# Will this change to a Trainium2 kernel pass its check?

The kernel runs 3 model parts in a row (ditxl, bertb, codegen350) on the 8 cores of one Trainium2 chip. It is written with Tile and Bass and kept as a source tree under src/, which a build step joins into one file. The check builds it, runs it in the instruction-level simulator with the race detector on, and compares the outputs with a reference. The source before the change passes.

## The change

~~~diff
--- a/src/bertb/config.py
+++ b/src/bertb/config.py
@@ -8,6 +8,6 @@
     return rank if rank < 6 else rank - 6
 B_V, B_O, G_A, B_A, B_DOWN, G_M, B_M, B_Q, B_K = 0, 6, 12, 18, 24, 30, 36, 42, 44
 C_GA, C_BA, C_UP, C_DOWN, ROWS = 46, 54, 62, 66, 74
-BROWS, WQKV, WO = 20, 22, 25
-WUP, WDN = (26, 27, 28, 29), (30, 31, 32, 36)
+BROWS, WQKV, WO = 18, 20, 23
+WUP, WDN = (26, 28, 29, 30), (31, 32, 33, 35)
 
--- a/src/codegen350/config.py
+++ b/src/codegen350/config.py
@@ -5,5 +5,5 @@
 EPS = 1e-5
 PIECE = 24
 GROUP = 8
-KEYS, WO, WQKV, VALUES, WUP, WDN = (35, 37, 33, 34), 38, 39, (42, 43, 44, 45), 46, 47
+KEYS, WO, WQKV, VALUES, WUP, WDN = (27, 34, 24, 25), 39, 36, (42, 43, 44, 45), 40, 41
 
--- a/src/codegen350/plan.py
+++ b/src/codegen350/plan.py
@@ -17,8 +17,9 @@
     return run(
         at,
         ("c_ya", [128, 8, XC, 48], BF, "boproj", "cqkv"), *((f"c_v{i}", CACHE, BF, "boproj", "cattn") for i in range(4)),
-        ("c_wqkv", [128, 3, KC, 128], BF, "boproj", "cqkv"),
     )
+def wqkv(at):
+    return run(at, ("c_wqkv", [128, 3, KC, 128], BF, "bup", "cqkv"))
 def wo(at):
     return run(at, ("c_wo", [128, D], BF, "boproj", "cout"))
 def weights(at):
--- a/src/common/sems.py
+++ b/src/common/sems.py
@@ -1,6 +1,6 @@
 from src.common.stream import NAMES as STREAM
 DITXL = (
-    "rows_m rows_1 rows_d co_pe co_dve md_pe md_act md_dve md_h md_ha x_m1 x_m2 sd_pe sd_dve sd_act x_st ln_nm ln_ev ln_evd ln_tp qk_pe qk_act qk_dve qv_pe qv_act qt_pe qt_act qt_dve own_pe own_dve "
+    "w_q w_v b1_pe b1_dve rows_m rows_1 rows_d co_pe co_dve md_pe md_act md_dve md_h md_ha x_m1 x_m2 sd_pe sd_dve sd_act x_st ln_nm ln_ev ln_evd ln_tp qk_pe qk_act qk_dve qv_pe qv_act qt_pe qt_act qt_dve own_pe own_dve "
     "x_mix0 x_mix1 op_pe op_dve op_act x_h2_00 x_h2_01 x_h2_02 x_h2_10 x_h2_11 x_h2_12 up_pe up_act dn_pe dn_dve "
     "x_ff_00 x_ff_01 x_ff_02 x_ff_10 x_ff_11 x_ff_12 rd_pe rd_dve "
     "ro_pe ro_act x_y0_0 x_y0_1"
@@ -11,5 +11,5 @@
 CODEGEN350 = (
     "rows_c cr_pe cr_dve ck_pe ck_act ck_dve x_hand_c cl_pe cl_dve cl_act cq_pe cq_dve cq_act cs_pe cs_dve cs_act cf_pe cf_act cf_dve x_part x_out"
 ).split()
-NAMES = ["su_pool", "su_fix", "hf_dve", "end", "sent", "sent_ff", "sent0", "own0", "sent1", "own1", "at_pe", "at_max", "at_row", "at_exp", "at_pv", "at_mix", *DITXL, *BERTB, *CODEGEN350, *STREAM]
+NAMES = ["su_pool", "su_fix", "end", "sent", "sent_ff", "sent0", "own0", "sent1", "own1", "at_pe", "at_max", "at_row", "at_exp", "at_pv", "at_mix", *DITXL, *BERTB, *CODEGEN350, *STREAM]
 
--- a/src/ditxl/columns.py
+++ b/src/ditxl/columns.py
@@ -1,6 +1,14 @@
 from src.common.kernel import ALU, BF
 from src.ditxl import config as c
 from src.ditxl.load import ROW_DMAS
+def first_biases(k, bank):
+    t, s = k.t, k.s
+    k.pe.wait_ge(s.rows_1, 16)
+    ps = k.bank(bank, dt=BF)[:, : c.M1]
+    k.pe.transpose(ps, t.d_rows1[:], t.ident[: c.M1, : c.M1]).then_inc(s.b1_pe, 1)
+    k.dve.wait_ge(s.b1_pe, 1)
+    k.dve.tensor_scalar(t.d_b1[:, 9:18], ps[:, 9:18], 1.0, None, ALU.add)
+    k.dve.tensor_copy(t.d_b1[:, 0:9], ps[:, 0:9]).then_inc(s.b1_dve, 1)
 def columns(k, bank):
     t, s = k.t, k.s
     k.pe.wait_ge(s.rows_d, 16 * ROW_DMAS)
--- a/src/ditxl/config.py
+++ b/src/ditxl/config.py
@@ -11,5 +11,5 @@
 AUG = 96
 M1, M2 = 18, 36
 B_MOD, B_O, B_DOWN, B_V, B_UP, B_Q, B_K, ROWS = 0, 36, 45, 54, 63, 68, 70, 72
-XO, WM1, X, WQ, WK, WV, WM2, WO, WUP, WDN, LOADS = 0, 2, 4, 10, 11, 12, 13, 15, 17, 18, 20
+XO, WM1, X, WK, WM2, WO, WUP, WDN, LOADS = 0, 2, 4, 10, 11, 13, 15, 16, 18
 
--- a/src/ditxl/heads.py
+++ b/src/ditxl/heads.py
@@ -1,25 +1,35 @@
 from src.common import attn
 from src.ditxl import config as c
-from src.ditxl import mod, qkv
+from src.ditxl import columns, mod, qkv
 def heads(k):
     t = k.t
     zero = dict(pe=0, max=0, row=0, exp=0, pv=0, mix=0)
     return attn.Heads(c.NT, c.E, c.AUG, c.SCALE, (0, 2, 6), (4, 5), (t.d_qT0, t.d_qT1), (t.d_kT0, t.d_kT1), t.d_vA, t.d_pT, t.d_nmax, t.d_rec, t.d_mix, zero)
 def run(k):
     a, s, pe = heads(k), k.s, k.pe
+    tile = lambda i: (attn.s_tile(k, a, 0, i), attn.maximum(k, a, 0, i))
+    bank = a.o_banks[1]
     qkv.tokens(k)
+    columns.columns(k, 4)
+    columns.second_biases(k)
+    qkv.turn(k, 0)
+    pe.wait_ge(s.co_dve, 1)
     qkv.v(k, 0)
-    qkv.turn(k, 0)
+    pe.wait_ge(s.qt_act, 1)
+    pe.wait_ge(s.qt_dve, 1)
+    tile(0)
+    qkv.turn(k, 1)
     qkv.v(k, 1)
-    qkv.turn(k, 1)
-    pe.wait_ge(s.qt_act, 1)
-    for i in range(c.NT):
-        if i < 3:
-            pe.wait_ge((s.qt_dve, s.qt_act, s.qt_dve)[i], (1, 2, 2)[i])
-        attn.s_tile(k, a, 0, i), attn.maximum(k, a, 0, i)
+    pe.wait_ge(s.qt_act, 2)
+    tile(1)
+    pe.wait_ge(s.qt_dve, 2)
+    tile(2)
     pe.wait_ge(s.qv_act, 2)
-    bank = a.o_banks[1]
-    attn.second_half(k, a, [
-        lambda: mod.second_sums(k, bank, 0, 18), lambda: mod.second_sums(k, bank, 18, 36), lambda: mod.second_rest(k, bank),
-        lambda: None, lambda: mod.second_rows(k, bank)])
+    mod.second_sums(k, bank)
+    tile(3)
+    mod.second_rest(k, bank)
+    tile(4)
+    mod.second_rows(k, bank)
+    tile(5)
+    attn.second_half(k, a)
 
--- a/src/ditxl/ln1.py
+++ b/src/ditxl/ln1.py
@@ -16,9 +16,9 @@
     if j >= 2:
         pe.wait_ge(s.ln_ev, j - 1)
         pe.wait_ge(s.ln_evd, j - 1)
-    slot, xh = k.bank(3 * (j % 2), 3), t.d_xh[:, j % 3, :].rearrange("n (p f) -> n p f", f=c.KC)
+    slot, xh = k.bank(3 * (j % 2), 3), t.d_xh[:, j % 3, :]
     for f in range(c.KC):
-        last = pe.matmul(slot[:, 128 * f : 128 * f + 128], xh[:, :, f], t.ident[:], start=True, stop=True)
+        last = pe.matmul(slot[:, 128 * f : 128 * f + 128], xh[:, 128 * f : 128 * f + 128], t.ident[:], start=True, stop=True)
     last.then_inc(s.ln_tp, 1)
 def empty(k, j):
     t, s, act, dve = k.t, k.s, k.act, k.dve
--- a/src/ditxl/load.py
+++ b/src/ditxl/load.py
@@ -1,11 +1,14 @@
 from src.common.stream import issue, issue_by_rank
 from src.ditxl import config as c
-def early_rows(k):
+def early(k):
     t, act, g = k.t, k.act, lambda n: k.ins["ditxl_" + n]
+    kp = lambda w: w.rearrange("(k p) n -> p k n", p=128)
     act.wait_ge(k.s.su_pool, 1)
     act.dma_start(t.d_cond[0:1, :], g("cond")[:, 0:128]).then_inc(k.s.rows_m, 16)
     act.dma_start(t.d_cond[1:2, :16], g("cond")[:, 128:144]).then_inc(k.s.rows_m, 16)
-    act.dma_start(t.d_bm1[:], g("b_mod")[0 : 2 * c.D].rearrange("(m p k) -> p m k", m=2, k=c.KC)).then_inc(k.s.rows_1, 16)
+    act.dma_start(t.d_rows1[:], g("b_mod")[0 : 2 * c.D].rearrange("(n p) -> n p", p=128)).then_inc(k.s.rows_1, 16)
+    act.dma_start(t.d_wqkv[:, 0], kp(g("w_q"))).then_inc(k.s.w_q, 16)
+    k.pool.dma_start(t.d_wqkv[:, 2], kp(g("w_v"))).then_inc(k.s.w_v, 16)
 def rows(k):
     t, sp, g = k.t, k.sp, lambda n: k.ins["ditxl_" + n]
     sp.wait_ge(k.s.su_pool, 2)
@@ -27,7 +30,7 @@
     issue_by_rank(k, c.XO, 2, lambda r: [(t.d_xo[c.L * h : c.L * (h + 1), :], xr[r, h]) for h in range(2)])
     issue(k, c.WM1, [(t.d_wm1[:], wm[0:128, :one]), (t.d_wm1b[:], wm[128:144, :one])])
     issue(k, c.X, [(t.d_x[:, j, :], x[:, j, :]) for j in range(c.NT)])
-    issue(k, c.WQ, [(t.d_wqkv[:, i], g("w_" + n).rearrange("(p k) n -> p k n", k=c.KC)) for i, n in enumerate("qkv")])
+    issue(k, c.WK, [(t.d_wqkv[:, 1], g("w_k").rearrange("(k p) n -> p k n", p=128))])
 def second(k):
     t, g = k.t, lambda n: k.ins["ditxl_" + n]
     kp = lambda w: w.rearrange("(k p) n -> p k n", p=128)
--- a/src/ditxl/mod.py
+++ b/src/ditxl/mod.py
@@ -1,5 +1,5 @@
 from src.common import exchange
-from src.common.kernel import ACT, ALU, AX, BF
+from src.common.kernel import ACT, ALU, BF
 from src.common.setup import IDENT
 from src.common.stream import RING
 from src.ditxl import config as c
@@ -18,16 +18,12 @@
     k.dve.wait_ge(s.md_dve, 2)
     k.dve.wait_ge(s.md_act, 1)
     k.dve.scalar_tensor_tensor(t.d_silu[:], t.d_th[:], 1.0, t.d_half[:], ALU.add, ALU.mult).then_inc(s.md_dve, 1)
-def sender_sums(k):
-    k.dve.wait_ge(k.s.su_pool, IDENT + 1)
-    for m in range(2):
-        k.dve.reduce_sum(k.t.half16[:, m : m + 1], k.t.ident_f[:16, 8 * m : 8 * m + 8], axis=AX.X).then_inc(k.s.hf_dve, 1)
-def sums(k, ps, w, blocks, load, first):
+def sums(k, ps, w, blocks, load):
     t, s, pe = k.t, k.s, k.pe
     pe.wait_ge(k.ring[load % RING], 16 * (load // RING + 1))
     pe.wait_ge(s.md_dve, 3)
     for b in blocks:
-        pe.matmul(ps[:, b : b + 1], w[:, 128 * b : 128 * b + 128], t.d_silu[:, 0:1], start=first and b == blocks[0], stop=False, skip_group_check=True)
+        pe.matmul(ps[:, b : b + 1], w[:, 128 * b : 128 * b + 128], t.d_silu[:, 0:1], start=b == 0, stop=False, skip_group_check=True)
 def rest(k, ps, w, n, load, mine, pe_at):
     t, s, pe, dve = k.t, k.s, k.pe, k.dve
     pe.wait_ge(k.ring[load % RING], 16 * (load // RING + 1))
@@ -44,28 +40,27 @@
     dve.wait_ge(s.md_pe, pe_at + 2)
     dve.tensor_copy(out[:], ps[:n, :128]).then_inc(s.md_dve, 1)
     k.pool.wait_ge(s.md_dve, dve_at + 2)
+def total(k, bank, n, every, sem, dve_at):
+    t, s, pe = k.t, k.s, k.pe
+    pe.wait_ge(sem, exchange.RECV)
+    pe.wait_ge(s.md_dve, dve_at + 2)
+    for r in range(8):
+        last = pe.matmul(k.bank(bank)[:, :n], every[:, r, :], t.ident_f[:n, :n], start=r == 0, stop=r == 7)
+    last.then_inc(s.md_pe, 1)
 def first(k, bank):
-    t = k.t
-    ps = k.bank(bank)
-    sums(k, ps, t.d_wm1, range(c.M1), c.WM1, True)
+    t, ps = k.t, k.bank(bank)
+    sums(k, ps, t.d_wm1, range(c.M1), c.WM1)
     rest(k, ps, t.d_wm1b, c.M1, c.WM1 + 1, t.d_m1, 1)
     rows(k, ps, c.M1, t.d_m1, t.d_m1r, 1, 3)
-    exchange.gather(k, t.d_m1a[:].rearrange("q (f n) -> q f n", n=128), t.d_m1r[:], k.s.x_m1, "R (m f) n -> S (m R) f n", m=2)
+    exchange.gather(k, t.d_m1a[:], t.d_m1r[:], k.s.x_m1, "R b f -> S b R f")
 def first_total(k, bank):
-    t, s, pe, dve = k.t, k.s, k.pe, k.dve
-    pe.wait_ge(s.x_m1, exchange.RECV)
-    pe.wait_ge(s.md_dve, 5)
-    pe.wait_ge(s.hf_dve, 2)
-    ps = k.bank(bank)[:, : c.M1]
-    parts = t.d_m1a[:].rearrange("q (p j) -> q p j", j=c.KC)
-    for j in range(c.KC):
-        last = pe.matmul(ps[:, 2 * j : 2 * j + 2], parts[:, :, j], t.half16[:], start=True, stop=True)
-    last.then_inc(s.md_pe, 1)
-    v = ps.rearrange("p (j m) -> p j m", m=2)
+    t, s, dve = k.t, k.s, k.dve
+    total(k, bank, c.M1, t.d_m1a, s.x_m1, 3)
+    ps = k.bank(bank)
     dve.wait_ge(s.md_pe, 4)
-    dve.wait_ge(s.rows_1, 16)
-    dve.tensor_add(t.d_sh1[:], v[:, :, 0], t.d_bm1[:, 0, :]).then_inc(s.md_dve, 1)
-    dve.scalar_tensor_tensor(t.d_sc1[:], v[:, :, 1], 1.0, t.d_bm1[:, 1, :], ALU.add, ALU.add).then_inc(s.md_dve, 1)
+    dve.wait_ge(s.b1_dve, 1)
+    dve.tensor_add(t.d_sh1[:], ps[:, 0:9], t.d_b1[:, 0:9]).then_inc(s.md_dve, 1)
+    dve.tensor_add(t.d_sc1[:], ps[:, 9:18], t.d_b1[:, 9:18]).then_inc(s.md_dve, 1)
 def apply_first(k):
     t, s, dve, act = k.t, k.s, k.dve, k.act
     dve.wait_ge(s.md_dve, 7)
@@ -80,8 +75,8 @@
             act.activation(t.d_hT[:, j, :], t.d_xT[:, j, :], ACT.Identity, bias=sh, scale=sc).then_inc(s.md_ha, 1)
         else:
             dve.tensor_scalar(t.d_hT[:, j, :], t.d_xT[:, j, :], sc, sh, ALU.mult, ALU.add).then_inc(s.md_h, 1)
-def second_sums(k, bank, b0, b1):
-    sums(k, k.bank(bank), k.t.d_wm2, range(b0, b1), c.WM2, b0 == 0)
+def second_sums(k, bank):
+    sums(k, k.bank(bank), k.t.d_wm2, range(c.M2), c.WM2)
 def second_rest(k, bank):
     rest(k, k.bank(bank), k.t.d_wm2b, c.M2, c.WM2 + 1, k.t.d_m2, 4)
 def second_rows(k, bank):
@@ -89,12 +84,8 @@
     rows(k, k.bank(bank), c.M2, t.d_m2, t.d_m2r, 4, 7)
     exchange.gather(k, t.d_m2a[:], t.d_m2r[:], k.s.x_m2, "R b f -> S b R f")
 def second_total(k, bank):
-    t, s, pe, dve = k.t, k.s, k.pe, k.dve
-    pe.wait_ge(s.x_m2, exchange.RECV)
-    pe.wait_ge(s.md_dve, 9)
-    for r in range(8):
-        last = pe.matmul(k.bank(bank)[:, : c.M2], t.d_m2a[:, r, :], t.ident_f[: c.M2, : c.M2], start=r == 0, stop=r == 7)
-    last.then_inc(s.md_pe, 1)
+    t, s, dve = k.t, k.s, k.dve
+    total(k, bank, c.M2, t.d_m2a, s.x_m2, 7)
     b = t.d_cols
     dve.wait_ge(s.md_pe, 7)
     dve.wait_ge(s.co_dve, 3)
--- a/src/ditxl/plan.py
+++ b/src/ditxl/plan.py
@@ -7,7 +7,7 @@
     return run(
         at,
         ("d_rows", [ROWS, 128], BF, "load", "ln1"), ("d_cols", [128, ROWS], F32, "ln1", "nout"), ("d_bm", [128, M2], F32, "ln1", "attn"),
-        ("d_bm1", [128, 2, KC], BF, "load", "ln1"), ("d_cond", [2, 128], BF, "load", "ln1"), ("d_cc", [128, 2], F32, "ln1", "ln1"),
+        ("d_rows1", [M1, 128], BF, "load", "ln1"), ("d_b1", [128, M1], F32, "ln1", "ln1"), ("d_cond", [2, 128], BF, "load", "ln1"), ("d_cc", [128, 2], F32, "ln1", "ln1"),
         ("d_th", [128, 2], F32, "ln1", "ln1"), ("d_half", [128, 2], F32, "ln1", "ln1"), ("d_silu", [128, 2], BF, "ln1", "attn"),
         ("d_m1", [128, M1], F32, "ln1", "ln1"), ("d_m1r", [M1, 128], F32, "ln1", "ln1"),
         ("d_sh1", col, F32, "ln1", "qkv"), ("d_sc1", col, F32, "ln1", "qkv"),
@@ -39,7 +39,7 @@
         ("d_xb", ch, F32, "attn", f), ("d_mT", ch, BF, f, f), ("d_rb", ch, BF, f, f), ("d_c", ch, BF, f, f),
         ("d_sq", ch, BF, f, f), ("d_rstd", [128, 2, L], F32, f, f), ("d_t", ch, BF, f, f),
     )
-    blocks, _ = run(mid, ("d_m1a", [16, D], F32, "load", "ln1"), ("d_m2a", [M2, 8, 128], F32, "load", "attn"))
+    blocks, _ = run(mid, ("d_m1a", [M1, 8, 128], F32, "load", "ln1"), ("d_m2a", [M2, 8, 128], F32, "load", "attn"))
     last, end = run(
         mid,
         ("d_h2", ch, BF, f, "upn"), ("d_out", [L, 2, D], BF, "upn", "nout"), ("d_r", ch, F32, f, "nout"), ("d_y", ch, BF, "dnc", "boproj"),
--- a/src/ditxl/qkv.py
+++ b/src/ditxl/qkv.py
@@ -15,8 +15,8 @@
 FIXED = 7
 def tokens(k):
     t, s, pe = k.t, k.s, k.pe
-    for i in (c.WQ, c.WK):
-        pe.wait_ge(k.ring[i % RING], 16 * (i // RING + 1))
+    pe.wait_ge(s.w_q, 16)
+    pe.wait_ge(k.ring[c.WK % RING], 16 * (c.WK // RING + 1))
     for j in range(c.KC):
         pe.wait_ge((s.md_h, s.md_h, s.md_ha)[j % 3], (2 * (j // 3) + 1, 2 * (j // 3) + 2, j // 3 + 1)[j % 3])
         for n in range(c.NT):
@@ -31,7 +31,7 @@
 def v(k, u):
     t, s, pe, act = k.t, k.s, k.pe, k.act
     if u == 0:
-        pe.wait_ge(k.ring[c.WV % RING], 16 * (c.WV // RING + 1))
+        pe.wait_ge(s.w_v, 16)
         act.wait_ge(s.su_fix, FIXED)
     ps = k.bank(V_BANK[u])
     for i in range(3):
--- a/src/plan.py
+++ b/src/plan.py
@@ -7,7 +7,7 @@
 f, z = "load", "cout"
 CONST, at = run(
     0,
-    ("ident", [128, 128], BF, f, z), ("ones", [128, 128], BF, f, z), ("ident_f", [128, 128], F32, f, z), ("half16", [16, 2], F32, f, z), ("eps6", [128, 1], F32, f, z), ("eps5", [128, 1], F32, f, z),
+    ("ident", [128, 128], BF, f, z), ("ones", [128, 128], BF, f, z), ("ident_f", [128, 128], F32, f, z), ("eps6", [128, 1], F32, f, z), ("eps5", [128, 1], F32, f, z),
 )
 D_COLS, at = d.columns(at)
 B_COLS, at = b.columns(at)
@@ -27,15 +27,16 @@
 ROWS, FIRST_AT = d.rows(ROWS_AT)
 B_ACTS, acts_end = b.acts(ROWS_AT)
 B_FIRST, k2_at = b.first(FIRST_AT)
+C_WQKV, _ = c.wqkv(FIRST_AT)
 C_ACTS, c_acts_end = c.acts(FIRST_AT + 13824)
-K2, k3_at = c.key(k2_at, 2, "oproj")
-K3, end = c.key(k3_at, 3, "oproj")
+K2, k3_at = c.key(k2_at, 2, "load")
+K3, end = c.key(k3_at, 3, "load")
 PLAN = CONST + D_COLS + B_COLS + C_CONSTS + EARLY + D_FF + B_FF + C_VALUES + C_WEIGHTS + MIDDLE + B_OVER_WO + B_OVER_FF
-PLAN += C_WO + ROWS + B_ACTS + B_FIRST + C_ACTS + K0 + K1 + K2 + K3
+PLAN += C_WQKV + C_WO + ROWS + B_ACTS + B_FIRST + C_ACTS + K0 + K1 + K2 + K3
 FREE = END - BASE - end
 assert values_end <= b_ff_at and k0_end <= MIDDLE_AT and weights_end <= k0_at and over_wo_end <= ff_at and wo_end <= ROWS_AT
 assert c_acts_end <= k2_at and acts_end <= FIRST_AT, (c_acts_end - k2_at, acts_end - FIRST_AT)
 assert FREE >= 0, FREE
 BEFORE = ("c_row", "c_cs", "c_one", "c_csc", "c_swap")
-LAST = {n for n, *_ in C_CONSTS + C_VALUES + C_WEIGHTS + C_WO + C_ACTS + K0 + K1 + K2 + K3 if n not in BEFORE} | {"ident", "ones", "eps5", "b_cols"}
+LAST = {n for n, *_ in C_CONSTS + C_VALUES + C_WEIGHTS + C_WO + C_WQKV + C_ACTS + K0 + K1 + K2 + K3 if n not in BEFORE} | {"ident", "ones", "eps5", "b_cols"}
 
--- a/src/schedule.py
+++ b/src/schedule.py
@@ -14,23 +14,20 @@
 def start(k):
     k.act.preload_act_table_set("exp_and_others")
     setup.constants(k)
+    load.early(k)
     qkv.fixed(k)
-    load.early_rows(k)
-    mod.sender_sums(k)
     stats.own(k, 6)
     mod.silu(k, 7)
     k.act.preload_act_table_set("natural_log_exp_and_others")
+    columns.first_biases(k, 5)
     mod.first(k, 7)
-    columns.columns(k, 4)
-    columns.second_biases(k)
     stats.columns(k, 6)
     for j in range(7):
         if j < 6:
             ln1.scale(k, j), ln1.turn(k, j)
         if j:
             ln1.empty(k, j - 1)
-        if j == 2:
-            mod.first_total(k, 7)
+    mod.first_total(k, 7)
     mod.apply_first(k)
 def ditxl(k):
     heads.run(k)
--- a/src/stream_order.py
+++ b/src/stream_order.py
@@ -10,28 +10,27 @@
     b.rows(k)
     b.first(k)
     g.rows(k)
-    b.up(k, 0)
+    g.keys(k, 2), g.keys(k, 3)
     wait(s.x_mix0, RECV)
     wait(s.at_pv, 2)
+    b.up(k, 0), g.keys(k, 0)
+    wait(s.x_h2_02, RECV)
     b.up(k, 1), b.up(k, 2)
-    wait(s.x_h2_02, RECV)
-    b.up(k, 3), b.down(k, 0)
     wait(s.x_hand1, RECV)
     wait(s.op_pe, 10)
-    b.down(k, 1), b.down(k, 2), g.keys(k, 2), g.keys(k, 3), g.keys(k, 0)
+    b.up(k, 3), b.down(k, 0), b.down(k, 1), b.down(k, 2)
     wait(s.x_bmix, RECV)
     wait(s.up_pe, 10)
     wait(s.dn_pe, 18)
-    b.down(k, 3)
-    g.keys(k, 1), g.out(k)
+    g.keys(k, 1), b.down(k, 3)
+    wait(s.bo_pe, 3)
+    g.qkv(k), g.out(k)
+    wait(s.bu_pe, 3)
+    g.ff(k)
     wait(s.rd_pe, 6)
     wait(s.sent_ff, 96)
-    g.qkv(k)
     g.values(k, 0), g.values(k, 1)
 def in_codegen(k):
-    s, wait = k.s, k.sp.wait_ge
-    wait(s.x_hand_c, RECV)
+    k.sp.wait_ge(k.s.x_hand_c, RECV)
     g.values(k, 2), g.values(k, 3)
-    wait(s.bu_pe, 3)
-    g.ff(k)
 
~~~

## Review

The change moves loads, slots and lifetimes across ditxl, bertb and codegen350. What does src/plan.py place where, and which regions does the new C_WQKV start at FIRST_AT overlap?

~~~text
$ cat -n src/plan.py | sed -n '1,60p'
1	from concourse import mybir
2	from src.common.arena import BASE, END, run
3	from src.bertb import plan as b
4	from src.codegen350 import plan as c
5	from src.ditxl import plan as d
6	BF, F32 = mybir.dt.bfloat16, mybir.dt.float32
7	f, z = "load", "cout"
8	CONST, at = run(
9	    0,
10	    ("ident", [128, 128], BF, f, z), ("ones", [128, 128], BF, f, z), ("ident_f", [128, 128], F32, f, z), ("half16", [16, 2], F32, f, z), ("eps6", [128, 1], F32, f, z), ("eps5", [128, 1], F32, f, z),
11	)
12	D_COLS, at = d.columns(at)
13	B_COLS, at = b.columns(at)
14	C_CONSTS, EARLY_AT = c.consts(at)
15	EARLY, MIDDLE_AT = d.early(EARLY_AT)
16	D_FF, b_ff_at = d.ff(EARLY_AT)
17	B_FF, k0_at = b.ff(b_ff_at)
18	K0, k0_end = c.key(k0_at, 0, "oproj")
19	C_VALUES, values_end = c.values(EARLY_AT)
20	C_WEIGHTS, weights_end = c.weights(b_ff_at)
21	MIDDLE, ROWS_AT = d.middle(MIDDLE_AT)
22	ff_at = MIDDLE_AT + 20736
23	B_OVER_WO, over_wo_end = b.over_wo(MIDDLE_AT)
24	B_OVER_FF, k1_at = b.over_ff(ff_at)
25	K1, wo_at = c.key(k1_at, 1, "boproj")
26	C_WO, wo_end = c.wo(wo_at)
27	ROWS, FIRST_AT = d.rows(ROWS_AT)
28	B_ACTS, acts_end = b.acts(ROWS_AT)
29	B_FIRST, k2_at = b.first(FIRST_AT)
30	C_ACTS, c_acts_end = c.acts(FIRST_AT + 13824)
31	K2, k3_at = c.key(k2_at, 2, "oproj")
32	K3, end = c.key(k3_at, 3, "oproj")
33	PLAN = CONST + D_COLS + B_COLS + C_CONSTS + EARLY + D_FF + B_FF + C_VALUES + C_WEIGHTS + MIDDLE + B_OVER_WO + B_OVER_FF
34	PLAN += C_WO + ROWS + B_ACTS + B_FIRST + C_ACTS + K0 + K1 + K2 + K3
35	FREE = END - BASE - end
36	assert values_end <= b_ff_at and k0_end <= MIDDLE_AT and weights_end <= k0_at and over_wo_end <= ff_at and wo_end <= ROWS_AT
37	assert c_acts_end <= k2_at and acts_end <= FIRST_AT, (c_acts_end - k2_at, acts_end - FIRST_AT)
38	assert FREE >= 0, FREE
39	BEFORE = ("c_row", "c_cs", "c_one", "c_csc", "c_swap")
40	LAST = {n for n, *_ in C_CONSTS + C_VALUES + C_WEIGHTS + C_WO + C_ACTS + K0 + K1 + K2 + K3 if n not in BEFORE} | {"ident", "ones", "eps5", "b_cols"}
~~~

Placement in src/plan.py uses bertb runs. Which bertb tiles lie in which run, and until which phase?

~~~text
$ grep -rnE . src/bertb/plan.py
1:from concourse import mybir
2:from src.common.arena import run
3:from src.bertb.config import D, E, FF, HC, KC, L, NT, ROWS, T
4:BF, F32 = mybir.dt.bfloat16, mybir.dt.float32
5:def columns(at):
6:    return run(at, ("b_rows", [ROWS, 128], BF, "load", "qkv"), ("b_cols", [128, ROWS], F32, "qkv", "cout"), ("b_up", [HC, 128], BF, "load", "bup"))
7:UP, DN = [128, KC, 768], [128, 6, D]
8:def first(at):
9:    return run(
10:        at,
11:        ("b_wqkv", [128, 3, KC, 128], BF, "load", "bqkv"), ("b_wo", [128, KC, D], BF, "load", "boproj"), ("b_pT", [128, 2, NT, T], BF, "battn", "battn"),
12:        ("b_wup0", UP, BF, "load", "bup"), ("b_wup1", UP, BF, "load", "bup"),
13:    )
14:def ff(at):
15:    return run(at, ("b_wup2", UP, BF, "oproj", "bup"), ("b_wup3", UP, BF, "oproj", "bup"), ("b_wdn0", DN, BF, "oproj", "bdn"))
16:def over_wo(at):
17:    return run(at, ("b_wdn1", DN, BF, "upc", "bdn"), ("b_wdn2", DN, BF, "upc", "bdn"), ("b_out", [L, D], BF, "bout", "bout"))
18:def over_ff(at):
19:    return run(at, ("b_wdn3", DN, BF, "boproj", "bdn"), ("b_hid", [128, HC, L], BF, "bup", "bdn"), ("b_x1b", [128, KC, L], F32, "boproj", "bdn"))
20:def acts(at):
21:    ch = [128, KC, L]
22:    return run(
23:        at,
24:        ("b_xa", [128, 8, KC, L], BF, "upc", "bqkv"),
25:        *((f"b_{n}{h}", [128, T], BF, "upc", "battn") for n in ("qT", "kT") for h in range(2)),
26:        ("b_vT", [128, T], BF, "bqkv", "bqkv"), ("b_vA", [128, NT, 2, E + 1], BF, "upc", "battn"),
27:        ("b_nmax", [128, 2 * NT], BF, "battn", "battn"), ("b_rec", [128, NT, 1], F32, "battn", "battn"),
28:        ("b_mix", [128, NT, 128], BF, "battn", "battn"), ("b_mr", [L, 8, 128], BF, "upc", "boproj"), ("b_mT", ch, BF, "boproj", "boproj"),
29:        ("b_xb", ch, F32, "bqkv", "boproj"), ("b_r", ch, F32, "boproj", "bdn"), ("b_rb", ch, BF, "boproj", "bdn"), ("b_c", ch, BF, "boproj", "bdn"),
30:        ("b_sq", ch, BF, "boproj", "bdn"), ("b_rstd", [128, L], F32, "boproj", "bdn"), ("b_t", ch, BF, "boproj", "bdn"),
31:        ("b_x1", ch, BF, "boproj", "bdn"), ("b_y", ch, BF, "bdn", "bout"),
32:    )
~~~

The diff edits the start phase in src/schedule.py. What is the order of phases in start there?

~~~text
$ grep -rnE . src/schedule.py
1:from concourse import mybir
2:from src.bertb import ff, qkv as bqkv
3:from src.bertb import heads as bheads
4:from src.bertb import oproj as boproj
5:from src.bertb import out as bout
6:from src.codegen350 import ff as cff
7:from src.codegen350 import keys, rot, scores
8:from src.codegen350 import qkv as cqkv
9:from src import stream_order as stream
10:from src.plan import LAST
11:from src.common import exchange, setup
12:from src.ditxl import columns, down, heads, ln1, load, mod, oproj, out, own, qkv, stats, up
13:BF = mybir.dt.bfloat16
14:def start(k):
15:    k.act.preload_act_table_set("exp_and_others")
16:    setup.constants(k)
17:    qkv.fixed(k)
18:    load.early_rows(k)
19:    mod.sender_sums(k)
20:    stats.own(k, 6)
21:    mod.silu(k, 7)
22:    k.act.preload_act_table_set("natural_log_exp_and_others")
23:    mod.first(k, 7)
24:    columns.columns(k, 4)
25:    columns.second_biases(k)
26:    stats.columns(k, 6)
27:    for j in range(7):
28:        if j < 6:
29:            ln1.scale(k, j), ln1.turn(k, j)
30:        if j:
31:            ln1.empty(k, j - 1)
32:        if j == 2:
33:            mod.first_total(k, 7)
34:    mod.apply_first(k)
35:def ditxl(k):
36:    heads.run(k)
37:    mod.second_total(k, 0)
38:    oproj.send_mix(k)
39:    own.own_rows(k, 2)
40:    bqkv.columns(k, 6)
(118 lines in all)
~~~

The diff changes waits in src/ditxl/qkv.py. What do tokens, turn, v and fixed do, with which banks and semaphores?

~~~text
$ cat -n src/ditxl/qkv.py | sed -n '1,80p'
1	from src.common.kernel import ACT, ALU
2	from src.common.stream import RING
3	from src.ditxl import config as c
4	TILE_BANK = (6, 7, 0, 1, 2, 3)
5	V_BANK = (4, 5)
6	TURN_BANK = ((6, 0), (2, 6))
7	def fixed(k):
8	    t, s, pool = k.t, k.s, k.pool
9	    todo = [(t.d_vA[:, :, :, c.E : c.E + 1], 1.0)] + [(v[64:128, :], 0.0) for v in (t.d_qT0, t.d_kT0, t.d_qT1, t.d_kT1)]
10	    todo += [(v[c.AUG : c.AUG + 1, :], 1.0) for v in (t.d_kT0, t.d_kT1)]
11	    pool.wait_ge(s.su_pool, 9)
12	    for i, (out, value) in enumerate(todo):
13	        pool.wait_ge(s.su_fix, i)
14	        pool.memset(out, value).then_inc(s.su_fix, 1)
15	FIXED = 7
16	def tokens(k):
17	    t, s, pe = k.t, k.s, k.pe
18	    for i in (c.WQ, c.WK):
19	        pe.wait_ge(k.ring[i % RING], 16 * (i // RING + 1))
20	    for j in range(c.KC):
21	        pe.wait_ge((s.md_h, s.md_h, s.md_ha)[j % 3], (2 * (j // 3) + 1, 2 * (j // 3) + 2, j // 3 + 1)[j % 3])
22	        for n in range(c.NT):
23	            last = pe.matmul(k.bank(TILE_BANK[n])[:, :288], t.d_hT[:, j, 128 * n : 128 * n + 128], t.d_wqkv[:, 0:2, j, :], start=j == 0, stop=j == c.KC - 1)
24	            if j == c.KC - 1:
25	                last.then_inc(s.qk_pe, 1)
26	    for n in range(c.NT):
27	        engine, done = ((k.act, s.qk_act), (k.dve, s.qk_dve))[n % 2]
28	        engine.wait_ge(s.qk_pe, n + 1)
29	        src = k.bank(TILE_BANK[n])[:, :288]
30	        (engine.copy(t.d_qk[:, n, :], src) if engine is k.act else engine.tensor_copy(t.d_qk[:, n, :], src)).then_inc(done, 1)
31	def v(k, u):
32	    t, s, pe, act = k.t, k.s, k.pe, k.act
33	    if u == 0:
34	        pe.wait_ge(k.ring[c.WV % RING], 16 * (c.WV // RING + 1))
35	        act.wait_ge(s.su_fix, FIXED)
36	    ps = k.bank(V_BANK[u])
37	    for i in range(3):
38	        for j in range(c.KC):
39	            n = 128 * (3 * u + i)
40	            last = pe.matmul(ps[:, 144 * i : 144 * i + 144], t.d_hT[:, j, n : n + 128], t.d_wqkv[:, 2, j, :], start=j == 0, stop=j == c.KC - 1)
41	    last.then_inc(s.qv_pe, 1)
42	    act.wait_ge(s.qv_pe, u + 1)
43	    act.copy(t.d_vA[:, 3 * u : 3 * u + 3, :, : c.E], ps[:, :432].rearrange("p (i h e) -> p i h e", i=3, h=2)).then_inc(s.qv_act, 1)
44	def turn(k, h):
45	    t, s, pe, act, dve = k.t, k.s, k.pe, k.act, k.dve
46	    pe.wait_ge(s.qk_act, 3)
47	    pe.wait_ge(s.qk_dve, 3)
48	    if h == 1:
49	        pe.wait_ge(s.qt_act, 1)
50	    for i in range(2):
51	        ps = k.bank(TURN_BANK[h][i], 2)
52	        for n in range(c.NT):
53	            at = 144 * i + c.E * h
54	            last = pe.matmul(ps[: c.E, 128 * n : 128 * n + 128], t.d_qk[:, n, at : at + c.E], t.ident[:], start=True, stop=True)
55	        last.then_inc(s.qt_pe, 1)
56	    q, kk = (t.d_qT0, t.d_qT1)[h], (t.d_kT0, t.d_kT1)[h]
57	    col = lambda at: t.d_cols[: c.E, at + h : at + h + 1]
58	    act.wait_ge(s.qt_pe, 2 * h + 1)
59	    act.activation(q[: c.E, :], k.bank(TURN_BANK[h][0], 2)[: c.E, : c.T], ACT.Identity, bias=col(c.B_Q)).then_inc(s.qt_act, 1)
60	    if h == 0:
61	        dve.wait_ge(s.su_fix, FIXED)
62	    dve.wait_ge(s.qt_pe, 2 * h + 2)
63	    dve.tensor_scalar(kk[: c.E, :], k.bank(TURN_BANK[h][1], 2)[: c.E, : c.T], col(c.B_K), None, ALU.add).then_inc(s.qt_dve, 1)
~~~

The diff edits src/ditxl/mod.py. What are the old bodies, including the md_dve and md_pe counts?

~~~text
$ cat -n src/ditxl/mod.py | sed -n '1,80p'
1	from src.common import exchange
2	from src.common.kernel import ACT, ALU, AX, BF
3	from src.common.setup import IDENT
4	from src.common.stream import RING
5	from src.ditxl import config as c
6	def silu(k, bank):
7	    t, s = k.t, k.s
8	    k.pe.wait_ge(s.su_pool, IDENT)
9	    k.pe.wait_ge(s.rows_m, 32)
10	    ps = k.bank(bank, dt=BF)[:, :2]
11	    k.pe.transpose(ps, t.d_cond[:], t.ident[:2, :2]).then_inc(s.md_pe, 1)
12	    k.dve.wait_ge(s.md_pe, 1)
13	    k.dve.tensor_copy(t.d_cc[:], ps).then_inc(s.md_dve, 1)
14	    k.act.wait_ge(s.md_dve, 1)
15	    k.act.activation(t.d_th[:], t.d_cc[:], ACT.Tanh, scale=0.5).then_inc(s.md_act, 1)
16	    k.dve.wait_ge(s.md_dve, 1)
17	    k.dve.tensor_scalar(t.d_half[:], t.d_cc[:], 0.5, None, ALU.mult).then_inc(s.md_dve, 1)
18	    k.dve.wait_ge(s.md_dve, 2)
19	    k.dve.wait_ge(s.md_act, 1)
20	    k.dve.scalar_tensor_tensor(t.d_silu[:], t.d_th[:], 1.0, t.d_half[:], ALU.add, ALU.mult).then_inc(s.md_dve, 1)
21	def sender_sums(k):
22	    k.dve.wait_ge(k.s.su_pool, IDENT + 1)
23	    for m in range(2):
24	        k.dve.reduce_sum(k.t.half16[:, m : m + 1], k.t.ident_f[:16, 8 * m : 8 * m + 8], axis=AX.X).then_inc(k.s.hf_dve, 1)
25	def sums(k, ps, w, blocks, load, first):
26	    t, s, pe = k.t, k.s, k.pe
27	    pe.wait_ge(k.ring[load % RING], 16 * (load // RING + 1))
28	    pe.wait_ge(s.md_dve, 3)
29	    for b in blocks:
30	        pe.matmul(ps[:, b : b + 1], w[:, 128 * b : 128 * b + 128], t.d_silu[:, 0:1], start=first and b == blocks[0], stop=False, skip_group_check=True)
31	def rest(k, ps, w, n, load, mine, pe_at):
32	    t, s, pe, dve = k.t, k.s, k.pe, k.dve
33	    pe.wait_ge(k.ring[load % RING], 16 * (load // RING + 1))
34	    for b in range(n):
35	        last = pe.matmul(ps[:, b : b + 1], w[:, 128 * b : 128 * b + 128], t.d_silu[:16, 1:2], start=False, stop=True, skip_group_check=True)
36	    last.then_inc(s.md_pe, 1)
37	    dve.wait_ge(s.md_pe, pe_at + 1)
38	    dve.tensor_copy(mine[:], ps[:, :n]).then_inc(s.md_dve, 1)
39	def rows(k, ps, n, mine, out, pe_at, dve_at):
40	    t, s, pe, dve = k.t, k.s, k.pe, k.dve
41	    pe.wait_ge(s.md_dve, dve_at + 1)
42	    pe.wait_ge(s.su_pool, IDENT + 1)
43	    pe.matmul(ps[:n, :128], mine[:], t.ident_f[:], start=True, stop=True).then_inc(s.md_pe, 1)
44	    dve.wait_ge(s.md_pe, pe_at + 2)
45	    dve.tensor_copy(out[:], ps[:n, :128]).then_inc(s.md_dve, 1)
46	    k.pool.wait_ge(s.md_dve, dve_at + 2)
47	def first(k, bank):
48	    t = k.t
49	    ps = k.bank(bank)
50	    sums(k, ps, t.d_wm1, range(c.M1), c.WM1, True)
51	    rest(k, ps, t.d_wm1b, c.M1, c.WM1 + 1, t.d_m1, 1)
52	    rows(k, ps, c.M1, t.d_m1, t.d_m1r, 1, 3)
53	    exchange.gather(k, t.d_m1a[:].rearrange("q (f n) -> q f n", n=128), t.d_m1r[:], k.s.x_m1, "R (m f) n -> S (m R) f n", m=2)
54	def first_total(k, bank):
55	    t, s, pe, dve = k.t, k.s, k.pe, k.dve
56	    pe.wait_ge(s.x_m1, exchange.RECV)
57	    pe.wait_ge(s.md_dve, 5)
58	    pe.wait_ge(s.hf_dve, 2)
59	    ps = k.bank(bank)[:, : c.M1]
60	    parts = t.d_m1a[:].rearrange("q (p j) -> q p j", j=c.KC)
61	    for j in range(c.KC):
62	        last = pe.matmul(ps[:, 2 * j : 2 * j + 2], parts[:, :, j], t.half16[:], start=True, stop=True)
63	    last.then_inc(s.md_pe, 1)
64	    v = ps.rearrange("p (j m) -> p j m", m=2)
65	    dve.wait_ge(s.md_pe, 4)
66	    dve.wait_ge(s.rows_1, 16)
67	    dve.tensor_add(t.d_sh1[:], v[:, :, 0], t.d_bm1[:, 0, :]).then_inc(s.md_dve, 1)
68	    dve.scalar_tensor_tensor(t.d_sc1[:], v[:, :, 1], 1.0, t.d_bm1[:, 1, :], ALU.add, ALU.add).then_inc(s.md_dve, 1)
69	def apply_first(k):
70	    t, s, dve, act = k.t, k.s, k.dve, k.act
71	    dve.wait_ge(s.md_dve, 7)
72	    dve.wait_ge(s.ln_ev, c.NT)
73	    dve.wait_ge(s.ln_evd, c.NT)
74	    act.wait_ge(s.md_dve, 7)
75	    act.wait_ge(s.ln_ev, c.NT)
76	    act.wait_ge(s.ln_evd, c.NT)
77	    for j in range(c.KC):
78	        sc, sh = t.d_sc1[:, j : j + 1], t.d_sh1[:, j : j + 1]
79	        if j % 3 == 2:
80	            act.activation(t.d_hT[:, j, :], t.d_xT[:, j, :], ACT.Identity, bias=sh, scale=sc).then_inc(s.md_ha, 1)
~~~

The diff adds a function first_biases in src/ditxl/columns.py. What do columns and second_biases there wait for and increment?

~~~text
$ grep -rnE . src/ditxl/columns.py
1:from src.common.kernel import ALU, BF
2:from src.ditxl import config as c
3:from src.ditxl.load import ROW_DMAS
4:def columns(k, bank):
5:    t, s = k.t, k.s
6:    k.pe.wait_ge(s.rows_d, 16 * ROW_DMAS)
7:    ps = k.bank(bank, dt=BF)[:, : c.ROWS]
8:    k.pe.transpose(ps, t.d_rows[:], t.ident[: c.ROWS, : c.ROWS]).then_inc(s.co_pe, 1)
9:    k.dve.wait_ge(s.co_pe, 1)
10:    k.dve.tensor_copy(t.d_cols[:], ps).then_inc(s.co_dve, 1)
11:def second_biases(k):
12:    t, s = k.t, k.s
13:    k.dve.wait_ge(s.co_dve, 1)
14:    k.dve.tensor_copy(t.d_bm[:], t.d_cols[:, 0:36]).then_inc(s.co_dve, 1)
15:    k.dve.wait_ge(s.co_dve, 2)
16:    k.dve.tensor_scalar(t.d_bm[:, 18:27], t.d_cols[:, 18:27], 1.0, None, ALU.add).then_inc(s.co_dve, 1)
~~~

src/ditxl/qkv.py line 59 lets ACT read d_cols after qt_pe, which PE can raise before DVE raises co_dve in the new heads order. Open hazards are d_cols on ACT, the Pool queue order and the memory of keys 2 and 3. Where does src wait on co_dve or read d_cols?

~~~text
$ grep -rnE 'co_dve|co_pe|d_cols|d_rows\b' src
src/ditxl/plan.py:9:        ("d_rows", [ROWS, 128], BF, "load", "ln1"), ("d_cols", [128, ROWS], F32, "ln1", "nout"), ("d_bm", [128, M2], F32, "ln1", "attn"),
src/ditxl/columns.py:8:    k.pe.transpose(ps, t.d_rows[:], t.ident[: c.ROWS, : c.ROWS]).then_inc(s.co_pe, 1)
src/ditxl/columns.py:9:    k.dve.wait_ge(s.co_pe, 1)
src/ditxl/columns.py:10:    k.dve.tensor_copy(t.d_cols[:], ps).then_inc(s.co_dve, 1)
src/ditxl/columns.py:13:    k.dve.wait_ge(s.co_dve, 1)
src/ditxl/columns.py:14:    k.dve.tensor_copy(t.d_bm[:], t.d_cols[:, 0:36]).then_inc(s.co_dve, 1)
src/ditxl/columns.py:15:    k.dve.wait_ge(s.co_dve, 2)
src/ditxl/columns.py:16:    k.dve.tensor_scalar(t.d_bm[:, 18:27], t.d_cols[:, 18:27], 1.0, None, ALU.add).then_inc(s.co_dve, 1)
src/ditxl/mod.py:87:def second_rows(k, bank):
src/ditxl/mod.py:98:    b = t.d_cols
src/ditxl/mod.py:100:    dve.wait_ge(s.co_dve, 3)
src/ditxl/up.py:24:        act.activation(t.d_hid[:n, m, :], k.bank(BANKS[m])[:n, :384], ACT.Gelu_apprx_tanh, bias=t.d_cols[:n, c.B_UP + m : c.B_UP + m + 1]).then_inc(s.up_act, 1)
src/ditxl/load.py:12:    r = t.d_rows
src/ditxl/qkv.py:57:    col = lambda at: t.d_cols[: c.E, at + h : at + h + 1]
src/ditxl/heads.py:24:        lambda: None, lambda: mod.second_rows(k, bank)])
src/ditxl/oproj.py:26:    dve.tensor_tensor(t.d_mT[:, u], ps, t.d_cols[:, c.B_V : c.B_V + 9].unsqueeze(2).to_broadcast([128, c.KC, c.L]), ALU.add).then_inc(s.op_dve, 1)
src/common/setup.py:5:    pool.memset(t.d_rows[:], 0.0).then_inc(s.su_pool, 1)
src/common/sems.py:3:    "rows_m rows_1 rows_d co_pe co_dve md_pe md_act md_dve md_h md_ha x_m1 x_m2 sd_pe sd_dve sd_act x_st ln_nm ln_ev ln_evd ln_tp qk_pe qk_act qk_dve qv_pe qv_act qt_pe qt_act qt_dve own_pe own_dve "
~~~

src/stream_order.py will wait on bo_pe, bu_pe, dn_pe, up_pe, op_pe, x_h2_02 and x_bmix. Where are bo_pe, bu_pe, up_pe, x_h2_02 and x_bmix incremented and waited?

~~~text
$ grep -rnE 'bo_pe|bu_pe|s\.up_pe|x_h2_|s\.rd_pe|x_bmix|bd_pe' src
src/ditxl/down.py:44:    mm.then_inc(s.rd_pe, 1)
src/ditxl/down.py:45:    dve.wait_ge(s.rd_pe, 3 * u + p + 1)
src/ditxl/up.py:12:    pe.wait_ge(getattr(s, f"x_h2_{u}{p}"), exchange.RECV)
src/ditxl/up.py:17:            last.then_inc(s.up_pe, 1)
src/ditxl/up.py:23:        act.wait_ge(s.up_pe, 5 * u + m + 1)
src/ditxl/oproj.py:53:        exchange.gather(k, t.d_h2a[:, u, :, f, :], t.d_h2[:, u, f, :], getattr(s, f"x_h2_{u}{p}"), "R p k l -> S p R k l")
src/common/sems.py:4:    "x_mix0 x_mix1 op_pe op_dve op_act x_h2_00 x_h2_01 x_h2_02 x_h2_10 x_h2_11 x_h2_12 up_pe up_act dn_pe dn_dve "
src/common/sems.py:9:    "rows_b rows_u bc_pe bc_dve bf_dve x_hand0 x_hand1 bq_pe bq_act bq_dve x_bmix bo_pe bo_dve bo_act bu_pe bu_act bd_pe bd_dve bd_act br_pe br_act x_y1_0"
src/stream_order.py:17:    wait(s.x_h2_02, RECV)
src/stream_order.py:22:    wait(s.x_bmix, RECV)
src/stream_order.py:23:    wait(s.up_pe, 10)
src/stream_order.py:27:    wait(s.rd_pe, 6)
src/stream_order.py:35:    wait(s.bu_pe, 3)
src/bertb/ff.py:27:        last.then_inc(s.bu_pe, 1)
src/bertb/ff.py:28:        act.wait_ge(s.bu_pe, q + 1)
src/bertb/ff.py:47:                last.then_inc(s.bd_pe, 1)
src/bertb/ff.py:50:        dve.wait_ge(s.bd_pe, g + 1)
src/bertb/ff.py:56:    m = Norm(t.b_r[:], t.b_rb[:], t.b_c[:], t.b_sq[:], t.b_rstd[:], t.b_t[:], t.eps5[:], c.D, STATS, (s.bd_pe, s.bd_dve, s.bd_act), {"pe": 2, "dve": 1, "act": 0})
src/bertb/oproj.py:14:    exchange.scatter(k, k.t.b_mr[:], k.t.b_mix[:], k.s.x_bmix, "R (S b) i f -> S (i b) R f")
src/bertb/oproj.py:18:    pe.wait_ge(s.x_bmix, exchange.RECV)
src/bertb/oproj.py:21:    last.then_inc(s.bo_pe, 1)
src/bertb/oproj.py:22:    dve.wait_ge(s.bo_pe, 1)
src/bertb/oproj.py:32:        last.then_inc(s.bo_pe, 1)
src/bertb/oproj.py:33:        dve.wait_ge(s.bo_pe, 2 + g)
src/bertb/oproj.py:38:    m = Norm(t.b_r[:], t.b_rb[:], t.b_c[:], t.b_sq[:], t.b_rstd[:], t.b_t[:], t.eps5[:], c.D, STATS, (s.bo_pe, s.bo_dve, s.bo_act), {"pe": 3, "dve": 2, "act": 0})
src/codegen350/qkv.py:12:    k.dve.wait_ge(k.s.bu_pe, 3)
~~~

The su_fix wait for ACT stands in v at src/ditxl/qkv.py line 35 and would now follow the first d_qT0 write. Which places wait on or raise su_fix, and where do the Pool sends stand?

~~~text
$ grep -rnE 'su_fix|exchange\.gather|exchange\.scatter' src
src/ditxl/down.py:32:            exchange.scatter(k, t.d_pr[:, u, :, f, :], t.d_part[:, :, f, :], getattr(s, f"x_ff_{u}{p}"), "R p S m l -> S p R m l", s.sent_ff)
src/ditxl/stats.py:22:    exchange.gather(k, t.d_sra[:], t.d_sr[:].rearrange("p (h l) -> p h l", h=2), s.x_st, "R p h l -> S p h R l")
src/ditxl/mod.py:53:    exchange.gather(k, t.d_m1a[:].rearrange("q (f n) -> q f n", n=128), t.d_m1r[:], k.s.x_m1, "R (m f) n -> S (m R) f n", m=2)
src/ditxl/mod.py:90:    exchange.gather(k, t.d_m2a[:], t.d_m2r[:], k.s.x_m2, "R b f -> S b R f")
src/ditxl/qkv.py:13:        pool.wait_ge(s.su_fix, i)
src/ditxl/qkv.py:14:        pool.memset(out, value).then_inc(s.su_fix, 1)
src/ditxl/qkv.py:35:        act.wait_ge(s.su_fix, FIXED)
src/ditxl/qkv.py:61:        dve.wait_ge(s.su_fix, FIXED)
src/ditxl/oproj.py:14:        exchange.scatter(k, t.d_mr[:, u], t.d_mix[64 * h : 64 * h + 64], (s.x_mix0, s.x_mix1)[u], "R (S a) j f -> S (a j) R f")
src/ditxl/oproj.py:53:        exchange.gather(k, t.d_h2a[:, u, :, f, :], t.d_h2[:, u, f, :], getattr(s, f"x_h2_{u}{p}"), "R p k l -> S p R k l")
src/common/sems.py:14:NAMES = ["su_pool", "su_fix", "hf_dve", "end", "sent", "sent_ff", "sent0", "own0", "sent1", "own1", "at_pe", "at_max", "at_row", "at_exp", "at_pv", "at_mix", *DITXL, *BERTB, *CODEGEN350, *STREAM]
src/bertb/qkv.py:29:    exchange.gather(k, t.b_xa[:, :, f, :], t.d_y[:, 0, f, :], (s.x_hand0, s.x_hand1)[p], "R p k l -> S p R k l")
src/bertb/oproj.py:14:    exchange.scatter(k, k.t.b_mr[:], k.t.b_mix[:], k.s.x_bmix, "R (S b) i f -> S (i b) R f")
src/codegen350/ff.py:49:    exchange.scatter(k, t.c_pr[:], t.c_part[:], s.x_part, "R t (S f) -> S t R f")
src/codegen350/ff.py:58:    exchange.gather(k, t.c_y[:], t.c_blk[:], s.x_out, "R t f -> S t R f")
src/codegen350/qkv.py:10:    exchange.gather(k, k.t.c_ya[:], k.t.b_y[:], k.s.x_hand_c, "R p k l -> S p R k l")
~~~

The last wait written before the new c_wqkv load at FIRST_AT in src/stream_order.py is for bo_pe 3. Which PE reads of b_wo stand before that count in src/bertb/oproj.py?

~~~text
$ cat -n src/bertb/oproj.py | sed -n '12,42p'
12	def send_mix(k, at_mix):
13	    k.pool.wait_ge(k.s.at_mix, at_mix)
14	    exchange.scatter(k, k.t.b_mr[:], k.t.b_mix[:], k.s.x_bmix, "R (S b) i f -> S (i b) R f")
15	def project(k):
16	    t, s, pe, dve = k.t, k.s, k.pe, k.dve
17	    ps = k.bank(TURN, dt=BF)[:, : c.KC * c.L].rearrange("p (f l) -> p f l", l=c.L)
18	    pe.wait_ge(s.x_bmix, exchange.RECV)
19	    for f in range(c.KC):
20	        last = pe.transpose(ps[:, f, :], t.b_mr[:, f, :], t.ident[: c.L, : c.L])
21	    last.then_inc(s.bo_pe, 1)
22	    dve.wait_ge(s.bo_pe, 1)
23	    dve.tensor_tensor(t.b_mT[:], ps, t.b_cols[:, c.B_V : c.B_V + 6].unsqueeze(2).to_broadcast([128, c.KC, c.L]), ALU.add).then_inc(s.bo_dve, 1)
24	    pe.wait_ge(k.ring[c.WO % RING], 16 * (c.WO // RING + 1))
25	    pe.wait_ge(s.bo_dve, 2)
26	    for g in range(2):
27	        out = k.bank(GROUP[g])[:, : 3 * c.L]
28	        for m in range(3):
29	            f = 3 * g + m
30	            for j in range(c.KC):
31	                last = pe.matmul(out[:, c.L * m : c.L * m + c.L], t.b_wo[:, j, 128 * f : 128 * f + 128], t.b_mT[:, j, :], start=j == 0, stop=j == c.KC - 1)
32	        last.then_inc(s.bo_pe, 1)
33	        dve.wait_ge(s.bo_pe, 2 + g)
34	        f = slice(3 * g, 3 * g + 3)
35	        dve.tensor_tensor(t.b_r[:, f, :], out.rearrange("p (f l) -> p f l", l=c.L), t.b_xb[:, f, :], ALU.add).then_inc(s.bo_dve, 1)
36	def ln(k):
37	    t, s = k.t, k.s
38	    m = Norm(t.b_r[:], t.b_rb[:], t.b_c[:], t.b_sq[:], t.b_rstd[:], t.b_t[:], t.eps5[:], c.D, STATS, (s.bo_pe, s.bo_dve, s.bo_act), {"pe": 3, "dve": 2, "act": 0})
39	    norm(k, m, 2, t.b_x1[:], t.b_cols[:, c.G_A : c.G_A + 6], t.b_cols[:, c.B_A : c.B_A + 6])
~~~

Which PE and ACT steps read b_wup tiles before bu_pe reaches 3 in src/bertb/ff.py?

~~~text
$ cat -n src/bertb/ff.py | sed -n '10,52p'
10	    pe.wait_ge(s.ro_act, 4)
11	    at = lambda q, i: k.bank(UP[q])[:, c.L * i : c.L * i + c.L]
12	    for q in range(3):
13	        for i in range(PER):
14	            m = PER * q + i
15	            pe.matmul(at(q, i), t.b_up[:], t.ident[: c.HC, m : m + 1].to_broadcast([c.HC, c.L]), start=i == 0, stop=False, skip_group_check=True)
16	    for q in range(3):
17	        for i in range(PER):
18	            m = PER * q + i
19	            if m % 6 == 0:
20	                n = c.WUP[m // 6]
21	                w = (t.b_wup0, t.b_wup1, t.b_wup2, t.b_wup3)[m // 6]
22	                pe.wait_ge(k.ring[n % RING], 16 * (n // RING + 1))
23	            for j in range(c.KC):
24	                if m == 0:
25	                    pe.wait_ge(s.bo_dve, 7 + j)
26	                last = pe.matmul(at(q, i), w[:, j, 128 * (m % 6) : 128 * (m % 6) + 128], t.b_x1[:, j, :], start=False, stop=j == c.KC - 1, skip_group_check=True)
27	        last.then_inc(s.bu_pe, 1)
28	        act.wait_ge(s.bu_pe, q + 1)
29	        act.activation(t.b_hid[:, PER * q : PER * q + PER, :], k.bank(UP[q])[:, : PER * c.L].rearrange("p (m l) -> p m l", l=c.L), ACT.Gelu_apprx_tanh).then_inc(s.bu_act, 1)
30	def residual(k):
31	    t, s, dve = k.t, k.s, k.dve
32	    dve.wait_ge(s.bo_dve, 12)
33	    dve.tensor_tensor(t.b_x1b[:], t.b_x1[:], t.b_cols[:, c.B_DOWN : c.B_DOWN + 6].unsqueeze(2).to_broadcast([128, c.KC, c.L]), ALU.add).then_inc(s.bd_dve, 1)
34	def down(k):
35	    t, s, pe, dve = k.t, k.s, k.pe, k.dve
36	    for q in range(3):
37	        pe.wait_ge(s.bu_act, q + 1)
38	        for n in ((0, 1), (2,), (3,))[q]:
39	            n = c.WDN[n]
40	            pe.wait_ge(k.ring[n % RING], 16 * (n // RING + 1))
41	        for f in range(c.KC):
42	            out = k.bank(DOWN[f // 3])[:, c.L * (f % 3) : c.L * (f % 3) + c.L]
43	            for j in range(PER * q, PER * q + PER):
44	                w = (t.b_wdn0, t.b_wdn1, t.b_wdn2, t.b_wdn3)[j // 6]
45	                last = pe.matmul(out, w[:, j % 6, 128 * f : 128 * f + 128], t.b_hid[:, j, :], start=j == 0 and f % 3 == 0, stop=j == c.HC - 1, skip_group_check=True)
46	            if q == 2 and f % 3 == 2:
47	                last.then_inc(s.bd_pe, 1)
48	    dve.wait_ge(s.bd_dve, 1)
49	    for g in range(2):
50	        dve.wait_ge(s.bd_pe, g + 1)
51	        f = slice(3 * g, 3 * g + 3)
52	        out = k.bank(DOWN[g])[:, : 3 * c.L].rearrange("p (f l) -> p f l", l=c.L)
~~~

The b_wo reads end at bo_pe 3 (src/bertb/oproj.py 26 to 32), the b_wup reads end at bu_pe 3, and Pool sends stand at mod.py line 53 and stats.py line 22. The co_dve grep over src showed waits in src/ditxl/columns.py and src/ditxl/mod.py, none on ACT.

## Verdict

1. The change moves columns.columns and second_biases from start to heads.run, after qkv.tokens, and moves loads and keys.
2. Before, DVE wrote d_cols (columns.py line 10) ahead of the steps that raise md_dve to 6 and 7 and ahead of its md_h steps, so PE and ACT followed it through apply_first.
3. Now DVE raises qk_dve 3 (qkv.py line 30) and only then waits co_pe 1 and writes d_cols, raising co_dve 1. In qkv.turn(k, 0) PE waits qk_act 3 and qk_dve 3 (lines 46 to 47) and raises qt_pe 1. ACT waits only qt_pe 1 (line 58) and reads d_cols as bias (line 59). The added pe.wait_ge(s.co_dve, 1) stands after that turn. The grep shows no ACT wait on co_dve. This likely fires.
4. ACT waits su_fix 7 only in v (line 35), now after its write of d_qT0 rows 64 to 71, which Pool zeroes in fixed. Pool later sends x_m1, which likely orders it; open.
5. c_wqkv overlays b_wqkv and b_wo; their reads end by bo_pe 3 (bertb/oproj.py lines 26 to 32): closed. ff keeps bu_pe 3. K2 and K3 lie past B_FIRST: closed.
6. Bank 4 is guarded by co_dve before v(0); banks 0, 1, 6, 7, 2, 3 by qt_act and qt_dve.
7. The heaviest risk is step 3: an unordered DVE write and ACT read of d_cols, a data race.

Forecast: data race.

## The check

~~~text
tile_stack_ditxl_bertb_codegen350.py: 42 modules, 1696 lines
E   concourse.bass_interp.WorkerRaceCondition: Worker process crashed during simulation: 1 (exit code 1), 2 (exit code 1), 3 (exit code 1), 4 (exit code 1), 5 (exit code 1), 6 (exit code 1), 7 (exit code 1), 8 (exit code 1)
E   Worker 1 raised bass_rust.RaceCondition: Single-core race (core 0)
E   READ(timed_kernel/d_cols_100) without proper synchronization with prior op WRITE(timed_kernel/d_cols_100) which is DVE instruction #37, but this READ is only synchronized with DVE instructions through #36.
E   Prior Instruction I-1874 : DVE TensorCopy wait:S[co_pe]>=1 out=[dt.float32@timed_kernel/d_cols_100_set:[[72, 128], [1, 72]]] in=[dt.bfloat16@banks_set+4096:[[8192, 128], [1, 72]]]  update:S[co_dve]++1 layer=timed_kernel
E   Current Instruction I-1894 : ACT Activation wait:S[qt_pe]>=1 out=[dt.bfloat16@timed_kernel/d_qT0_151_set:[[768, 72], [1, 768]]] in=[dt.float32@banks_set+3072:[[4096, 72], [1, 768]], dt.float32@timed_kernel/d_cols_100_set+68:[[72, 72], [1, 1]], 1, 0] func=ActivationFunctionType.Identity  update:S[qt_act]++1 layer=timed_kernel
E   Prior WRITE AP: PhysicalAccessPattern(ap=[[72, 128], [1, 72]], offset=0, dtype=dt.float32, dynamic_ap_info=None, memref='timed_kernel/d_cols_100', memsetref='timed_kernel/d_cols_100_set', shape_register=None, bass_ap=None)
E   Current READ AP: PhysicalAccessPattern(ap=[[72, 72], [1, 1]], offset=68, dtype=dt.float32, dynamic_ap_info=None, memref='timed_kernel/d_cols_100', memsetref='timed_kernel/d_cols_100_set', shape_register=None, bass_ap=None)
E   Shadow view of prior WRITE:364
E   Shadow view of current READ:399
E   Prior Instruction Traceback:
E     File "test_sim_stack_ditxl_bertb_codegen350.py", line 1161, in test_tile_stack_ditxl_bertb_codegen350
E       _rtest()
E     File "test_sim_stack_ditxl_bertb_codegen350.py", line 867, in test_tile_stack_ditxl_bertb_codegen350
E       _ret = tile_stack_ditxl_bertb_codegen350_kernel(tc, ins, outs)
E     File "src/main.py:27, in tile_stack_ditxl_bertb_codegen350_kernel
E       schedule__program(k)
E     File "src/schedule.py:104, in schedule__program
E       schedule__ditxl(k)
E     File "src/schedule.py:33, in schedule__ditxl
E       ditxl_heads__run(k)
E     File "src/ditxl/heads.py:13, in ditxl_heads__run
E       ditxl_columns__columns(k, 4)
E     File "src/ditxl/columns.py:18, in ditxl_columns__columns
E       k.dve.tensor_copy(t.d_cols[:], ps).then_inc(s.co_dve, 1)
E   Current Instruction Traceback:
E     File "test_sim_stack_ditxl_bertb_codegen350.py", line 1161, in test_tile_stack_ditxl_bertb_codegen350
E       _rtest()
E     File "test_sim_stack_ditxl_bertb_codegen350.py", line 867, in test_tile_stack_ditxl_bertb_codegen350
E       _ret = tile_stack_ditxl_bertb_codegen350_kernel(tc, ins, outs)
E     File "src/main.py:27, in tile_stack_ditxl_bertb_codegen350_kernel
E       schedule__program(k)
E     File "src/schedule.py:104, in schedule__program
E       schedule__ditxl(k)
E     File "src/schedule.py:33, in schedule__ditxl
E       ditxl_heads__run(k)
E     File "src/ditxl/heads.py:15, in ditxl_heads__run
E       ditxl_qkv__turn(k, 0)
E     File "src/ditxl/qkv.py:59, in ditxl_qkv__turn
E       act.activation(q[: ditxl_config__E, :], k.bank(ditxl_qkv__TURN_BANK[h][0], 2)[: ditxl_config__E, : ditxl_config__T], common_kernel__ACT.Identity, bias=col(ditxl_config__B_Q)).then_inc(s.qt_act, 1)
E   caused by RuntimeError: in instruction I-1894: OpDebugInfo(OpDebugInfoData { op_name: None, tensorizer_id: None, filename: Some("tile_stack_ditxl_bertb_codegen350.py"), lineno: Some(1331), bass_funcname: Some("ditxl_qkv__turn"), kernel_name: Some("test_tile_stack_ditxl_bertb_codegen350:timed_kernel"), 
E   (The other workers' errors are in this exception's `raised`, and on stderr.)
1 failed
~~~

## Finding the cause

The check reported a RaceCondition on d_cols between DVE I-1874 and ACT I-1894, the pair named in the trace. The su_fix order on ACT stays open, since the message does not speak of it. Does one ACT wait on co_dve ahead of the bias read cure the report?

The message names a race on d_cols: DVE TensorCopy I-1874 (src/ditxl/columns.py line 18, waits co_pe 1, raises co_dve) writes it and ACT Activation I-1894 (src/ditxl/qkv.py line 59, waits qt_pe 1) reads it as the bias. The change moved columns.columns behind qkv.tokens in src/ditxl/heads.py. DVE raises qk_dve 3 before that copy; PE waits qk_act 3 and qk_dve 3 in turn and raises qt_pe 1, so ACT is ordered only through DVE instruction 36, while the copy is 37. The pe.wait_ge(s.co_dve, 1) in heads.py stands after qkv.turn(k, 0) and comes too late. Before the change, the copy stood in start ahead of the DVE steps that ACT and PE follow.

~~~diff
--- a/src/ditxl/qkv.py
+++ b/src/ditxl/qkv.py
@@ -55,6 +55,8 @@
         last.then_inc(s.qt_pe, 1)
     q, kk = (t.d_qT0, t.d_qT1)[h], (t.d_kT0, t.d_kT1)[h]
     col = lambda at: t.d_cols[: c.E, at + h : at + h + 1]
+    if h == 0:
+        act.wait_ge(s.co_dve, 1)
     act.wait_ge(s.qt_pe, 2 * h + 1)
     act.activation(q[: c.E, :], k.bank(TURN_BANK[h][0], 2)[: c.E, : c.T], ACT.Identity, bias=col(c.B_Q)).then_inc(s.qt_act, 1)
     if h == 0:
~~~

The race on d_cols should go away, since ACT then waits for co_dve 1 before the bias read, and DVE reaches co_dve 1 without needing ACT beyond tokens. The kernel likely passes; the remaining doubt is the d_qT0 write on ACT ahead of its su_fix wait.

~~~text
tile_stack_ditxl_bertb_codegen350.py: 42 modules, 1698 lines
Relative error of output 0 in the simulator: 2.491e-03
Relative error of output 1 in the simulator: 5.698e-03
Relative error of output 2 in the simulator: 7.312e-03
1 passed
~~~

## Why

The change moves columns.columns from start to src/ditxl/heads.py, behind qkv.tokens. DVE now raises qk_dve to 3 before it writes d_cols and raises co_dve. In qkv.turn(k, 0), PE waits for qk_act 3 and qk_dve 3 and raises qt_pe; ACT waits for qt_pe 1 and reads d_cols as its bias. The added PE wait on co_dve stands after that turn. The RaceCondition says that the read is synchronized with DVE only through instruction 36, while the copy is 37. With act.wait_ge(s.co_dve, 1) put ahead of the read and nothing else altered, the check passed.

In these runs the bias read of d_cols held where ACT was ordered behind the DVE copy, through later DVE steps or by its own co_dve wait, and failed where that order ended at an earlier DVE step.

Read before the verdict: src/plan.py:1-60, src/ditxl/qkv.py:1-80, src/ditxl/mod.py:1-80, src/bertb/oproj.py:12-42, src/bertb/ff.py:10-52.
